# Will this change to a Trainium2 kernel pass its check?

The kernel runs 3 model parts in a row (glmedge, zamba, falcon3) on the 8 cores of one Trainium2 chip. It is written with Tile and Bass and kept as a source tree under src/, which a build step joins into one file. The check builds it, runs it in the instruction-level simulator with the race detector on, and compares the outputs with a reference. The source before the change passes.

## The change

~~~diff
--- a/src/falcon3/setup.py
+++ b/src/falcon3/setup.py
@@ -13,8 +13,11 @@
     for q in range(4):
         quarter = slice(32 * q, 32 * q + 32)
         pool.tensor_copy(t("fold")[quarter, :], t("ident")[quarter, quarter])
-    pool.memset(t("pay3")[:], 0.0)
+    for name in ("pay3", "qall", "y3g"):
+        pool.memset(t(name)[:], 0.0)
+def landing(k):
+    k.pool.memset(k.t("land")[:], 0.0)
 def zeros(k):
-    for name in ("qbd", "pbd", "qall", "y3g", "land"):
-        k.pool.memset(k.t(name)[:], 0.0)
+    k.dve.memset(k.t("qbd")[:], 0.0)
+    k.dve.tick(k.dve.memset(k.t("pbd")[:], 0.0))
 
--- a/src/order1.py
+++ b/src/order1.py
@@ -46,13 +46,13 @@
     x.gather(t("x1g1")[:], t("pay1")[:])
     with section(k, "project2") as do:
         do(ffn.stats, 0)
+        do(project.product, 2)
         do(ffn.gate, 0, 0)
-        do(project.product, 2)
+        do(project.pack, 2)
         do(ffn.up, 0, 0)
-        do(project.pack, 2)
         do(taps.spread)
     x.gather(t("x1g2")[:], t("pay2")[:])
-    issue("loads3", [k.stream.hold("pay0"), *load.ffn(k, "gate", 1), *load.ffn(k, "up", 1), *load.down(k)])
+    issue("loads3", [k.stream.hold("pay0"), *load.ffn(k, "gate", 1), k.stream.hold("pay2"), *load.ffn(k, "up", 1), *load.down(k)])
     issue("loads4", [*load2.first(k), *load2.gate(k)])
     with section(k, "ffn01") as do:
         do(ffn.stats, 1)
--- a/src/order2.py
+++ b/src/order2.py
@@ -33,7 +33,8 @@
         do(inproj.narrow, 1)
         do(taps.columns, 0)
         do(steps.rows, 0)
-        do(steps.values, 0)
+        do(steps.scaled, 0)
+        do(steps.skipped, 0)
         do(inproj.values, 1)
         do(steps.widths, 1)
         do(scan.fades, 0, 0)
@@ -44,6 +45,7 @@
         do(scan.mix, 0, 0)
         do(down.pack, 2)
     x.gather(t("x1g2")[:], t("pay2")[:])
+    setup3.landing(k)
     issue("loads6", [*load3.keys(k, 0), *load3.keys(k, 1)])
     with section(k, "ssm0") as do:
         do(gate.combine, 0)
@@ -52,17 +54,19 @@
         do(gate.turn, 0)
         do(taps.columns, 1)
         do(steps.rows, 1)
-        do(steps.values, 1)
+        do(steps.scaled, 1)
+        do(steps.skipped, 1)
         do(gate.out, 0, 0, 1, 2, 3)
     x.scatter(t("recv0")[:], t("part0")[:])
     x.rows(0, 0, t("res20")[:])
     with section(k, "hand") as do:
+        do(scan.fades, 1, 0)
+        do(scan.links, 1, 0)
         do(inproj.stats, 2)
         do(inproj.narrow, 2)
+        do(setup3.zeros)
         do(inproj.values, 2)
         do(steps.widths, 2)
-        do(scan.fades, 1, 0)
-        do(scan.links, 1, 0)
         do(taps.weigh, 2)
         do(inproj.gate, 2)
         do(gate.leave, 0)
@@ -72,7 +76,6 @@
     x.gather(t("h3g")[:], t("pay3")[:])
     for b in (1, 2):
         x.rows(0, b, t(f"res2{b}")[:])
-    setup3.zeros(k)
     issue("loads7", load3.values(k))
     with section(k, "products3") as do:
         do(scan.mix, 1, 0)
@@ -85,7 +88,8 @@
         do(steps.rows, 2)
         do(scan.fades, 2, 0)
         do(scan.links, 2, 0)
-        do(steps.values, 2)
+        do(steps.scaled, 2)
+        do(steps.skipped, 2)
         do(gate.turn, 1)
         do(qkv3.products)
         do(keys.keys, 1)
--- a/src/zamba/plan.py
+++ b/src/zamba/plan.py
@@ -30,12 +30,12 @@
     a.place("tapped", m.A3 + 7680, [P, c.WIDE])
     a.place("pgT", m.A3 + 9984, [64, 2, 3, P])
     a.place("runT", m.A3 + 11520, [72, 3, P])
-    a.place("vdt", m.A5 + 8192, [P, 3, 8, 64])
     a.place("mT", m.A7, [P, c.OCH, P])
     a.place("step", m.A7 + 1024, [P, 16, 8], F32)
     a.place("dsp", m.A9 + 1024, [P, 3, 24])
     a.place("rsp", m.A9 + 1184, [P, 72])
     a.place("pg", m.A7 + 3072, [P, P])
     for b in range(c.BLOCKS):
+        a.place(f"vdt{b}", m.A5 + 8192 + b * 1024, [P, 8, 64])
         a.place(f"res3{b}", m.A7 + 1536 + b * 512, [P, 256])
 
--- a/src/zamba/scan.py
+++ b/src/zamba/scan.py
@@ -40,7 +40,7 @@
     k.pe.wait(*now.get(f"mask{i}"), *now.get(f"vdt{r}"))
     for h in range(8):
         out = k.acc.f32[:, h * 64 : (h + 1) * 64]
-        mm = k.pe.matmul(out, lhsT=mask[:, h, :], rhs=t("vdt")[:, r, h, :], start=r == h == 0, stop=r == b and h == 7)
+        mm = k.pe.matmul(out, lhsT=mask[:, h, :], rhs=t(f"vdt{r}")[:, h, :], start=r == h == 0, stop=r == b and h == 7)
     full = k.pe.tick(mm)
     now.post(f"mask{i} read", full)
     now.post("acc", full)
--- a/src/zamba/steps.py
+++ b/src/zamba/steps.py
@@ -46,16 +46,20 @@
     ready = k.dve.tick(k.dve.tensor_copy(k.t("runT")[:, b, :], bank.bf[0:72, 0:P]))
     bank.free(ready)
     now.post(f"runT{b}", ready)
-def values(k, b):
+def wide(a):
+    return a.unsqueeze(2).broadcast_to([P, 8, 64])
+def scaled(k, b):
     t, now = k.t, k.now
+    k.dve.wait(*now.get("val"), *now.get("dt"))
     v = t("val")[:].rearrange("p (h e) -> p h e", h=8)
-    wide = lambda a: a.unsqueeze(2).broadcast_to([P, 8, 64])
-    k.dve.wait(*now.get("val"), *now.get("dt"))
-    ready = k.dve.tick(k.dve.tensor_tensor(t("vdt")[:, b, :, :], v, wide(t("step")[:, 4, :]), ALU.mult))
+    ready = k.dve.tick(k.dve.tensor_tensor(t(f"vdt{b}")[:], v, wide(t("step")[:, 4, :]), ALU.mult))
     now.post("vdt ready", ready)
     now.post(f"vdt{b}", ready)
+def skipped(k, b):
+    t, now = k.t, k.now
     k.pool.wait(*now.get("val"), *now.get("vskip read"))
-    skip = k.pool.tick(k.pool.tensor_tensor(t("vskip")[:].rearrange("p (h e) -> p h e", h=8), v, wide(t("skip")[:]), ALU.mult))
+    v, out = (t(name)[:].rearrange("p (h e) -> p h e", h=8) for name in ("val", "vskip"))
+    skip = k.pool.tick(k.pool.tensor_tensor(out, v, wide(t("skip")[:]), ALU.mult))
     now.post("vskip", skip)
-    now.post("val read", ready, skip)
+    now.post("val read", *now.get(f"vdt{b}"), skip)
 
~~~

## Review

The change moves memsets, splits a tile vdt, adds a hold of pay2 in the load queue and reorders steps inside sections. This call asks which files src/ holds, so that the placement, order and semaphore code can be found.

~~~text
$ wc -l src/*
    1 src/NAME
  206 src/build.py
   47 src/common/arena.py
   39 src/common/consts.py
   23 src/common/ctx.py
   46 src/common/exchange.py
   51 src/common/lanes.py
    2 src/common/loads.py
   15 src/common/norms.py
   31 src/common/partial.py
   19 src/common/payload.py
   15 src/common/plan.py
   35 src/common/stream.py
    8 src/common/types.py
   77 src/falcon3/attend.py
    7 src/falcon3/config.py
   17 src/falcon3/hand.py
   18 src/falcon3/keys.py
   18 src/falcon3/load.py
   17 src/falcon3/out.py
   42 src/falcon3/plan.py
   60 src/falcon3/qkv.py
   19 src/falcon3/setup.py
   59 src/glmedge/attend.py
    9 src/glmedge/config.py
   20 src/glmedge/down.py
   21 src/glmedge/enter.py
   41 src/glmedge/ffn.py
   29 src/glmedge/load.py
   54 src/glmedge/plan.py
   17 src/glmedge/project.py
   54 src/glmedge/qkv.py
   34 src/main.py
   85 src/order1.py
  135 src/order2.py
   36 src/schedule.py
    9 src/zamba/config.py
   40 src/zamba/gate.py
   39 src/zamba/inproj.py
   22 src/zamba/load.py
   40 src/zamba/plan.py
   46 src/zamba/scan.py
   10 src/zamba/setup.py
   60 src/zamba/steps.py
   51 src/zamba/taps.py
 1724 total
~~~

The listing names order1.py, order2.py, zamba/steps.py and falcon3/setup.py among the files of src/. This call asks in which order the sections of order2.py issue their work around the moved setup and scan steps.

~~~text
$ cat -n src/order2.py | sed -n '1,80p'
1	from src.common.lanes import section
2	from src.falcon3 import attend as attend3
3	from src.falcon3 import hand, keys
4	from src.falcon3 import load as load3
5	from src.falcon3 import out as out3
6	from src.falcon3 import qkv as qkv3
7	from src.falcon3 import setup as setup3
8	from src.glmedge import down, ffn
9	from src.zamba import gate, inproj, scan, steps, taps
10	from src.zamba import load as load2
11	def layer2(k):
12	    t, x, issue = k.t, k.exchange, k.stream.issue
13	    with section(k, "down2") as do:
14	        do(inproj.stats, 0)
15	        do(inproj.narrow, 0)
16	        do(down.leave, 1)
17	        do(ffn.turn, 2, 1)
18	        do(inproj.values, 0)
19	        do(steps.widths, 0)
20	        do(taps.weigh, 0)
21	        do(down.product, 2, 0)
22	        do(down.pack, 1)
23	        do(down.product, 2, 1, 2, 3)
24	    x.gather(t("x1g1")[:], t("pay1")[:])
25	    x.scatter(t("recv2")[:, :, 0:256], t("part0")[:, :, 0:256])
26	    setup3.constants(k)
27	    issue("loads5", [k.stream.hold("pay1"), k.stream.hold("part0"), *load2.out(k), *load3.constants(k), *load3.products(k), *load3.out(k)])
28	    with section(k, "first") as do:
29	        do(inproj.gate, 0)
30	        do(steps.sums, 0)
31	        do(taps.shift, 0)
32	        do(inproj.stats, 1)
33	        do(inproj.narrow, 1)
34	        do(taps.columns, 0)
35	        do(steps.rows, 0)
36	        do(steps.values, 0)
37	        do(inproj.values, 1)
38	        do(steps.widths, 1)
39	        do(scan.fades, 0, 0)
40	        do(scan.links, 0, 0)
41	        do(down.leave, 2)
42	        do(taps.weigh, 1)
43	        do(inproj.gate, 1)
44	        do(scan.mix, 0, 0)
45	        do(down.pack, 2)
46	    x.gather(t("x1g2")[:], t("pay2")[:])
47	    issue("loads6", [*load3.keys(k, 0), *load3.keys(k, 1)])
48	    with section(k, "ssm0") as do:
49	        do(gate.combine, 0)
50	        do(steps.sums, 1)
51	        do(taps.shift, 1)
52	        do(gate.turn, 0)
53	        do(taps.columns, 1)
54	        do(steps.rows, 1)
55	        do(steps.values, 1)
56	        do(gate.out, 0, 0, 1, 2, 3)
57	    x.scatter(t("recv0")[:], t("part0")[:])
58	    x.rows(0, 0, t("res20")[:])
59	    with section(k, "hand") as do:
60	        do(inproj.stats, 2)
61	        do(inproj.narrow, 2)
62	        do(inproj.values, 2)
63	        do(steps.widths, 2)
64	        do(scan.fades, 1, 0)
65	        do(scan.links, 1, 0)
66	        do(taps.weigh, 2)
67	        do(inproj.gate, 2)
68	        do(gate.leave, 0)
69	        do(steps.sums, 2)
70	        do(taps.shift, 2)
71	        do(hand.hand)
72	    x.gather(t("h3g")[:], t("pay3")[:])
73	    for b in (1, 2):
74	        x.rows(0, b, t(f"res2{b}")[:])
75	    setup3.zeros(k)
76	    issue("loads7", load3.values(k))
77	    with section(k, "products3") as do:
78	        do(scan.mix, 1, 0)
79	        do(scan.fades, 1, 1)
80	        do(scan.links, 1, 1)
~~~

order2.py shows zeros after the gather into h3g, and the diff shows loads3 after the gather of pay2. Open hazards: overlapping bytes of qall, y3g, land, qbd, pbd; lost waits on val and vdt; hold counts. This call asks how stream.py counts a hold.

~~~text
$ cat -n src/common/stream.py | sed -n '1,35p'
1	RUN = 512
2	class Stream:
3	    DEPTH = 16
4	    def __init__(self, k):
5	        self.k, self.turn = k, 0
6	        self.sems = [k.tc.alloc_semaphore(f"load{i}") for i in range(self.DEPTH)]
7	    def issue(self, name, loads, lane=None, run=RUN):
8	        k, done, landed, held = self.k, {}, {}, []
9	        queue = lane.eng if lane else k.sp
10	        with k.nc.allow_non_contiguous_dma(reason="columns of weights and small constants"):
11	            with k.tc.tile_critical(name=name, done=done):
12	                for tensor, place, source in loads:
13	                    if source is None:
14	                        queue.clobber_nop([queue.lower_ap(place)])
15	                        held.append(k.arena[tensor][:])
16	                        continue
17	                    sem = self.sems[self.turn % self.DEPTH]
18	                    self.turn += 1
19	                    count = landed.get(id(sem), 0)
20	                    if count:
21	                        queue.wait_ge(sem, count)
22	                    for to, of in pieces(place, source, run):
23	                        queue.dma_start(out=to, in_=of).then_inc(sem, 16)
24	                        count += 16
25	                    landed[id(sem)] = count
26	                    done.setdefault((sem, count), []).extend([k.arena[tensor][:], *held])
27	                    held = []
28	    def hold(self, tensor):
29	        place = self.k.arena[tensor][:]
30	        return tensor, place, None
31	def pieces(place, source, run):
32	    width = place.shape[-1]
33	    for first in range(0, width, run):
34	        at = (slice(None),) * (len(place.shape) - 1) + (slice(first, min(first + run, width)),)
35	        yield place[at], source[at]
~~~

A hold issues a clobber_nop on the held tile's place in the load queue and adds the tile to the done entry of the next load. This call asks how a section orders its steps, since setup3.zeros would now be run through do.

~~~text
$ cat -n src/common/lanes.py | sed -n '1,51p'
1	from contextlib import contextmanager
2	class Lane:
3	    def __init__(self, tc, eng, name):
4	        self.eng, self.sem = eng, tc.alloc_semaphore(name)
5	        self.start()
6	    def __getattr__(self, name):
7	        return getattr(self.eng, name)
8	    def start(self):
9	        self.count, self.seen = 0, {}
10	    def tick(self, inst):
11	        inst.then_inc(self.sem, 1)
12	        self.count += 1
13	        return self, self.count
14	    def wait(self, *marks):
15	        for lane, count in filter(None, marks):
16	            if self.seen.get(id(lane), 0) < count:
17	                self.eng.wait_ge(lane.sem, count)
18	                self.seen[id(lane)] = count
19	class Section:
20	    def __init__(self, k):
21	        self.k, self.used, self.ends, self.spans, self.marks = k, {}, {}, {}, {}
22	        self.stage = set()
23	    def post(self, name, *marks):
24	        self.marks[name] = marks
25	    def get(self, name):
26	        return self.marks.get(name, ())
27	    def do(self, stage, *args):
28	        before, self.stage = [lane.count for lane in self.k.lanes], set()
29	        stage(self.k, *args)
30	        for name in self.stage:
31	            span = self.spans.setdefault(name, {})
32	            span.update((i, lane.count) for i, lane in enumerate(self.k.lanes) if lane.count > before[i])
33	    def ends_of(self, name):
34	        if name in self.ends:
35	            return self.ends[name]
36	        span = self.spans.get(name) or {i: lane.count for i, lane in enumerate(self.k.lanes) if lane.count}
37	        return [(self.k.lanes[i], count) for i, count in span.items()]
38	@contextmanager
39	def section(k, name):
40	    for lane in k.lanes:
41	        lane.start()
42	    done, k.now = {}, Section(k)
43	    with k.tc.tile_critical(name=name, done=done):
44	        yield k.now.do
45	        for lane in k.lanes:
46	            if lane.count:
47	                done[lane.sem, lane.count] = []
48	        for tensor, whole in k.now.used.items():
49	            for lane, count in k.now.ends_of(tensor):
50	                done.setdefault((lane.sem, count), []).append(whole)
51	    k.now = None
~~~

This call asks at which offsets the third stage places pay3, qall, y3g, land, qbd and pbd.

~~~text
$ cat -n src/falcon3/plan.py | sed -n '1,42p'
1	from src.common import plan as m
2	from src.common.types import F32, P
3	from src.falcon3 import config as c
4	def place(a):
5	    a.place("w3", m.W_3, [P, c.CHUNKS, 512])
6	    a.place("wo3", m.W_O3, [P, c.CHUNKS, 256])
7	    a.place("vc", m.CACHE_V, [P, c.MINE, 2, c.HD])
8	    for i in range(2):
9	        a.place(f"kc{i}", m.CACHE_K + i * 4096, [P, 4, 2, c.HD])
10	        a.place(f"kT{i}", m.KT + i * 8192, [P, 8, 2, c.PAST])
11	    a.place("qbd", m.W_U2, [P, 2, c.TILES, c.STEP * c.EACH])
12	    a.place("pbd", m.W_U2 + 2176, [P, 2, c.TILES, c.STEP * c.EACH])
13	    a.place("q3g", m.G_3, [c.SEQ, 2, 512])
14	    a.place("m3g", m.G_3 + 8192, [P, 8, 64])
15	    a.place("h3g", m.G_3 + 9216, [P, 8, 80])
16	    a.place("y3g", m.G_3 + 10496, [c.SEQ, 8, 256])
17	    a.place("land", m.A4, [P, 8, 256])
18	    o = m.W_Z2
19	    for i in range(2):
20	        a.place(f"turn{i}", o + i * 3072, [c.SEQ, 6, P], F32)
21	    a.place("qr", o + 6656, [c.SEQ, c.G, 2, P])
22	    a.place("kr", o + 7680, [c.SEQ, 2, P])
23	    a.place("p3", o + 8192, [P, 272], F32)
24	    a.place("p3n", o + 9280, [P, 272])
25	    a.place("mix3", o + 9824, [P, c.HD])
26	    a.place("vn", o + 10336, [c.MINE, c.HD])
27	    a.place("q3s", o + 10848, [c.SEQ, 512])
28	    a.place("y3s", o + 11872, [c.SEQ, 256])
29	    a.place("m3s", o + 12384, [P, 64])
30	    a.place("m3c", o + 12512, [P, c.CHUNKS, c.SEQ])
31	    a.place("q3p", o + 13536, [P, 512])
32	    o = m.A8
33	    a.place("qall", o, [P, 2, c.TILES, 32])
34	    a.place("kTn", o + 1376, [P, 2, c.MINE])
35	    a.place("pTn", o + 1440, [c.MINE, P])
36	    a.place("pay3", o + 512, [P, 80])
37	    a.place("pick", o + 672, [P, c.SEQ])
38	    a.place("half", o + 736, [c.SEQ, c.MINE])
39	    a.place("own", o + 768, [P, c.MINE])
40	    a.place("fold", o + 800, [P, c.SEQ])
41	    a.place("cos3", o + 864, [c.SEQ, P])
42	    a.place("sin3", o + 1120, [c.SEQ, P])
~~~

This call asks at which offsets the second stage places its tiles, among them vdt, val and vskip.

~~~text
$ cat -n src/zamba/plan.py | sed -n '1,40p'
1	from src.common import plan as m
2	from src.common.types import F32, P
3	from src.zamba import config as c
4	def place(a):
5	    a.place("wv2", m.W_U1, [P, c.CHUNKS, c.VAL])
6	    a.place("ws2", m.W_U2, [P, c.CHUNKS, 136])
7	    a.place("wz2", m.W_Z2, [P, c.CHUNKS, c.VAL])
8	    for n in range(4):
9	        a.place(f"wo2{n}", m.W_O2 + n * 4096, [P, c.OCH, 512])
10	    o = m.CONST + 3328
11	    a.place("taps", o, [P, c.TAPS, c.WIDE])
12	    a.place("taps4", m.W_D + 16384, [c.TAPS, c.WIDE])
13	    a.place("rows", o + 5120, [P, 3, 8])
14	    a.place("dtb", o + 5184, [P, 8], F32)
15	    a.place("decay", o + 5216, [P, 8], F32)
16	    a.place("skip", o + 5248, [P, 8], F32)
17	    a.place("m", o + 5376, [P, c.VAL], F32)
18	    a.place("mb", o + 7424, [P, c.VAL])
19	    a.place("link", o + 8448, [P, P])
20	    a.place("u0", m.A6 + 3072, [P, c.WIDE])
21	    a.place("u1", m.A6, [P, c.WIDE])
22	    a.place("sz0", m.A6 + 6144, [P, c.VAL])
23	    a.place("sz1", m.A3 + 8960, [P, c.VAL])
24	    a.place("val", m.A6 + 1536, [P, c.VAL])
25	    a.place("vskip", m.A6 + 4608, [P, c.VAL])
26	    for i in range(2):
27	        a.place(f"tapped{i}", m.A3 + i * 3840, [P, c.TAPS - 1, c.WIDE])
28	        a.place(f"fade{i}", m.A5 + i * 2048, [P, 8, P])
29	        a.place(f"mask{i}", m.A5 + 4096 + i * 2048, [P, 8, P])
30	    a.place("tapped", m.A3 + 7680, [P, c.WIDE])
31	    a.place("pgT", m.A3 + 9984, [64, 2, 3, P])
32	    a.place("runT", m.A3 + 11520, [72, 3, P])
33	    a.place("vdt", m.A5 + 8192, [P, 3, 8, 64])
34	    a.place("mT", m.A7, [P, c.OCH, P])
35	    a.place("step", m.A7 + 1024, [P, 16, 8], F32)
36	    a.place("dsp", m.A9 + 1024, [P, 3, 24])
37	    a.place("rsp", m.A9 + 1184, [P, 72])
38	    a.place("pg", m.A7 + 3072, [P, P])
39	    for b in range(c.BLOCKS):
40	        a.place(f"res3{b}", m.A7 + 1536 + b * 512, [P, 256])
~~~

This call asks at which offsets the first stage places its tiles, for overlap with those of the second and third stage.

~~~text
$ cat -n src/glmedge/plan.py | sed -n '1,54p'
1	from src.common import plan as m
2	from src.common.types import F32, P
3	from src.glmedge import config as c
4	def place(a):
5	    a.place("wo1", m.W_O1, [P, c.CHUNKS, c.SLICE])
6	    for i, at in enumerate((m.A2, m.A2 + 4096, m.W_D)):
7	        a.place(f"hT{i}", at, [P, c.CHUNKS, P])
8	    for i in range(2):
9	        a.place(f"wqkv{i}", m.W_QKV + i * 8192, [P, c.CHUNKS // 2, c.QKV])
10	        a.place(f"wg{i}", m.W_G + i * 12288, [P, c.CHUNKS, 384])
11	        a.place(f"wu{i}", m.W_U + i * 12288, [P, c.CHUNKS, 384])
12	    for n in range(4):
13	        a.place(f"wd{n}", m.W_D + n * 6144, [P, c.FCH, 512])
14	    for b in range(c.BLOCKS):
15	        a.place(f"in{b}", m.W_U1 + b * 4096, [P, c.D])
16	        a.place(f"recv{b}", m.A1 + b * 4352, [P, 8, 272])
17	        a.place(f"mixg{b}", m.A3 + b * 4096, [P, 8, 2, P])
18	        a.place(f"x1g{b}", m.A4 + b * 4352, [P, 8, 272])
19	        a.place(f"mixs{b}", m.A8 + b * 512, [P, 2, P])
20	        a.place(f"pay{b}", m.A8 + 1536 + b * 544, [P, 272])
21	    for i in range(2):
22	        a.place(f"part{i}", m.A2 + i * 4352, [P, 8, 272])
23	        a.place(f"sil{i}", m.A6 + i * 768, [P, 384])
24	        a.place(f"hid{i}", m.A6 + 1536 + i * 1536, [P, c.FF])
25	        a.place(f"hidT{i}", m.A6 + 4608 + i * 1536, [P, c.FCH, P])
26	    o = m.A5
27	    a.place("qkT", o, [P, 3, 3, P])
28	    a.place("v1", o + 2304, [P, 3, P])
29	    a.place("qkb0", o + 3072, [P, 3, P])
30	    a.place("qkb1", m.W_U1 + 13056, [P, 3, P])
31	    a.place("rot0", m.W_U1 + 12288, [P, 3, 64], F32)
32	    a.place("rot1", o + 3840, [P, 3, 64], F32)
33	    a.place("rot2", o + 4608, [P, 3, 32, 2], F32)
34	    for i, at in enumerate((o + 5376, m.A6)):
35	        a.place(f"prob{i}", at, [P, 2, 384], F32)
36	        a.place(f"probn{i}", at + 3072, [P, 2, 384])
37	        a.place(f"probT{i}", at + 4608, [P, 2, 3, P])
38	    a.place("x_sl", m.A7, [P, 3, c.SLICE])
39	    for b in range(c.BLOCKS):
40	        a.place(f"res1{b}", m.A7 + 1536 + b * 1024, [P, c.SLICE], F32)
41	        a.place(f"res2{b}", m.A7 + 4608 + b * 512, [P, c.SLICE])
42	    s = m.A8 + 3168
43	    for i, name in enumerate([f"r{n}{b}" for n in range(1, 5) for b in range(3)] + ["soft0", "soft1", "ss4", "r5", "soft3"]):
44	        a.place(name, s + 32 * i, [P, 8], F32)
45	    a.place("gains", s + 544, [P, 32], F32)
46	    for i in range(2):
47	        a.place(f"xb{i}", s + 672 + i * 512, [P, c.SLICE])
48	    a.place("tree", m.CACHE_K, [P, 4, 256], F32)
49	    a.place("graw", s + 2720, [32, P])
50	    a.place("cos1", s + 2976, [P, 3, 32])
51	    a.place("sin1", s + 3168, [P, 3, 32])
52	    a.place("cos2", m.A9 + 1024, [P, 3, 64])
53	    a.place("junk", m.A9, [P, 512])
54	    a.place("wide", m.A4 + 8704, [P, c.D])
~~~

Offsets are relative to bases such as A4, A8, G_3. This call asks for the values of those bases.

~~~text
$ cat -n src/common/plan.py | sed -n '1,15p'
1	W_QKV, W_O1, W_G, W_U, W_D, W_U1, W_U2 = 0, 16384, 24576, 49152, 73728, 98304, 114688
2	W_Z2, W_O2, W_3, KT = W_QKV, W_G, W_G + 16384, W_G + 32768
3	CACHE_V, CACHE_K, W_O3 = W_U1, W_O1, W_D + 16384
4	G_3 = W_D
5	CONST = 119296
6	A1 = CONST + 12288
7	A2 = A1 + 13056
8	A3 = A2 + 8704
9	A4 = A3 + 13056
10	A5 = A4 + 13056
11	A6 = A5 + 11520
12	A7 = A6 + 7680
13	A8 = A7 + 6144
14	A9 = A8 + 6528
15	END = 212_800
~~~

This call asks which tiles steps.py reads and writes around values, val, vskip, dt and vdt.

~~~text
$ cat -n src/zamba/steps.py | sed -n '1,60p'
1	from src.common.types import ACTF, ALU, P, X
2	def split(k, parts, src, rest, *marks):
3	    for i, part in enumerate(parts):
4	        k.dve.wait(*marks)
5	        done = k.dve.tick(k.dve.tensor_copy(part, src))
6	        if i < 2:
7	            k.dve.wait(done)
8	            done = k.dve.tick(k.dve.tensor_tensor(rest[i], src, part, ALU.subtract))
9	            src, marks = rest[i], (done,)
10	    return done
11	def widths(k, b):
12	    t, now, s = k.t, k.now, k.t("step")
13	    x, below, e, log, dt, dec, r0, r1 = (s[:, i, :] for i in range(8))
14	    k.dve.wait(*now.get("step"), *now.get("vdt ready"))
15	    lower = k.dve.tick(k.dve.scalar_tensor_tensor(below, x, -1.0, x, ALU.mult, ALU.min))
16	    k.act.preload_act_table_set("natural_log_exp_and_others")
17	    k.act.wait(lower)
18	    exp = k.act.tick(k.act.activation(e, below, ACTF.Exp))
19	    k.act.wait(exp)
20	    ln = k.act.tick(k.act.activation(log, e, ACTF.Ln, bias=1.0))
21	    k.dve.wait(ln)
22	    wide = k.dve.tick(k.dve.scalar_tensor_tensor(dt, x, 0.0, log, ALU.max, ALU.add))
23	    now.post("step read", wide)
24	    k.dve.wait(wide)
25	    dec_ready = k.dve.tick(k.dve.tensor_tensor(dec, dt, t("decay")[:], ALU.mult))
26	    dsp = t("dsp")
27	    now.post("dt", wide)
28	    now.post(f"dsp{b}", split(k, [dsp[:, b, 8 * i : 8 * i + 8] for i in range(3)], dec, (r0, r1), dec_ready))
29	def sums(k, b):
30	    t, now, bank = k.t, k.now, k.tr.hold(k.pe)
31	    k.pe.wait(*now.get(f"dsp{b}"))
32	    for i in range(b + 1):
33	        mm = k.pe.matmul(bank.f32[:, 0:24], lhsT=t("ones" if i < b else "upper")[:], rhs=t("dsp")[:, i, :], start=i == 0, stop=i == b)
34	    full = k.pe.tick(mm)
35	    s, rsp = t("step"), t("rsp")
36	    k.dve.wait(full, *now.get("rsp read"))
37	    run = k.dve.tick(k.dve.reduce_sum(s[:, 8, :], bank.f32[:, 0:24].rearrange("p (s h) -> p h s", s=3), X))
38	    bank.free(run)
39	    now.post("rsp", split(k, [rsp[:, 32 * i : 32 * i + 8] for i in range(3)], s[:, 8, :], (s[:, 6, :], s[:, 7, :]), run))
40	def rows(k, b):
41	    now, bank = k.now, k.tr.hold(k.pe)
42	    k.pe.wait(*now.get("rsp"))
43	    full = k.pe.tick(k.pe.transpose(bank.bf[0:72, 0:P], k.t("rsp")[:], k.t("ident")[:]))
44	    now.post("rsp read", full)
45	    k.dve.wait(full)
46	    ready = k.dve.tick(k.dve.tensor_copy(k.t("runT")[:, b, :], bank.bf[0:72, 0:P]))
47	    bank.free(ready)
48	    now.post(f"runT{b}", ready)
49	def values(k, b):
50	    t, now = k.t, k.now
51	    v = t("val")[:].rearrange("p (h e) -> p h e", h=8)
52	    wide = lambda a: a.unsqueeze(2).broadcast_to([P, 8, 64])
53	    k.dve.wait(*now.get("val"), *now.get("dt"))
54	    ready = k.dve.tick(k.dve.tensor_tensor(t("vdt")[:, b, :, :], v, wide(t("step")[:, 4, :]), ALU.mult))
55	    now.post("vdt ready", ready)
56	    now.post(f"vdt{b}", ready)
57	    k.pool.wait(*now.get("val"), *now.get("vskip read"))
58	    skip = k.pool.tick(k.pool.tensor_tensor(t("vskip")[:].rearrange("p (h e) -> p h e", h=8), v, wide(t("skip")[:]), ALU.mult))
59	    now.post("vskip", skip)
60	    now.post("val read", ready, skip)
~~~

This call asks which tiles and marks inproj.py uses for stats, narrow, values and gate.

~~~text
$ cat -n src/zamba/inproj.py | sed -n '1,39p'
1	from src.common import norms
2	from src.common.types import ACTF, ALU, P
3	from src.zamba import config as c
4	def stats(k, b):
5	    r = k.t(f"r3{b}")[:, 0:1]
6	    k.now.post(f"r3{b}", norms.gathered(k, r, k.t(f"x1g{b}")[:, :, 256:258], c.D, c.EPS))
7	def product(k, b, name, n):
8	    x, w, bank = k.t(f"x1g{b}"), k.t(name), k.mm.hold(k.pe)
9	    for ch in range(c.CHUNKS):
10	        j = ch % 2 * P
11	        mm = k.pe.matmul(bank.f32[:, 0:n], lhsT=x[:, ch // 2, j : j + P], rhs=w[:, ch, :], start=ch == 0, stop=ch == c.CHUNKS - 1)
12	    full = k.pe.tick(mm)
13	    k.last(name, full)
14	    k.last(f"x1g{b}", full, *k.now.get(f"r3{b}"))
15	    return bank, full
16	def narrow(k, b):
17	    t, now, r = k.t, k.now, k.t(f"r3{b}")[:, 0:1]
18	    bank, full = product(k, b, "ws2", 136)
19	    k.dve.wait(full, *now.get(f"r3{b}"), *now.get("step read"))
20	    ready = k.dve.tick(k.dve.scalar_tensor_tensor(t("step")[:, 0, :], bank.f32[:, 128:136], r, t("dtb")[:], ALU.mult, ALU.add))
21	    now.post("step", ready)
22	    k.act.wait(ready, *now.get(f"u{b % 2} read"))
23	    ready = k.act.tick(k.act.activation(t(f"u{b % 2}")[:, c.VAL : c.WIDE], bank.f32[:, 0:128], ACTF.Copy, scale=r))
24	    bank.free(ready)
25	    now.post(f"u{b % 2} narrow", ready)
26	def values(k, b):
27	    bank, full = product(k, b, "wv2", c.VAL)
28	    k.act.wait(full, *k.now.get(f"r3{b}"), *k.now.get(f"u{b % 2} read"))
29	    r = k.t(f"r3{b}")[:, 0:1]
30	    ready = k.act.tick(k.act.activation(k.t(f"u{b % 2}")[:, 0 : c.VAL], bank.f32, ACTF.Copy, scale=r))
31	    bank.free(ready)
32	    k.now.post(f"u{b % 2} wide", ready)
33	def gate(k, b):
34	    bank, full = product(k, b, "wz2", c.VAL)
35	    k.act.wait(full, *k.now.get(f"r3{b}"), *k.now.get(f"sz{b % 2} read"))
36	    r = k.t(f"r3{b}")[:, 0:1]
37	    ready = k.act.tick(k.act.activation(k.t(f"sz{b % 2}")[:], bank.f32, ACTF.Silu, scale=r))
38	    bank.free(ready)
39	    k.now.post(f"sz{b % 2}", ready)
~~~

The bytes of ws2 and of qbd plus pbd start at one base W_U2, and zeros now runs inside hand after narrow(2), whose dve wait covers the full mark. For the hold of pay2, this call asks where the docs describe tile_critical, its done argument, and clobber_nop.

~~~text
$ grep -rnE 'tile_critical|clobber_nop|done=' docs
(library or docs, not printed)
~~~

The grep in docs pointed to programming-models/02-tile.md lines 118 to 180, on critical sections, done and clobber_nop. This call asks whether a hold in the middle of loads3 can block the queue or lose a wait.

~~~text
$ cat -n docs/trainium-docs/programming-models/02-tile.md | sed -n '133,184p'
(library or docs, not printed)
~~~

Tile page on sections with done=: Tile holds back each instruction in the body until the work issued before the section on that instruction's own tensors is done, and at the edges of the body it also orders aliases, tensors that alloc_sbuf_tensor_at placed on shared bytes under different names. No hazard was seen to fire; TILES in falcon3/config.py was not read.

## Verdict

1. zeros moves into hand. qbd and pbd lie at W_U2, each 2176 bytes, and ws2 there takes 16 * 136 * 2 = 4352 bytes. Tile does not order aliases inside a body, so this weighs most. inproj.py line 19 makes dve wait for the last ws2 matmul of narrow(2); the memsets follow on dve, so it closes.
2. land covers A4 to A4 + 4096, inside x1g0. Its last listed reader is inproj.gate(0) in section first, ahead of landing; Tile orders aliases across sections. Closed.
3. y3g at W_D + 10496 shares bytes with wd1 and wd2. down.product(2) in down2 precedes constants. qall at A8 shares bytes with mixs0; its end rests on TILES, likely 4, unread.
4. vdt splits into three tiles of 1024 bytes at the same addresses. scaled posts vdt{b}; skipped joins it with its own mark for val read; mix waits for vdt{r}. Closed.
5. The hold of pay2 makes the queue wait for a gather issued before it, which needs no load of loads3. No cycle was found; loads5 uses the same pattern with pay1.

Forecast: passes.

## The check

~~~text
tile_stack_glmedge_zamba_falcon3.py: 43 modules, 1573 lines
Relative error of output 0 in the simulator: 4.263e-03
Relative error of output 1 in the simulator: 6.478e-03
Relative error of output 2 in the simulator: 7.307e-03
1 passed
~~~

## What the pass rests on

The check passed, so the closed hazards held in the run. The question is whether the shared bytes of ws2 and qbd plus pbd rest on the dve wait of narrow(2): this patch puts both memsets on pool, whose lane no line of narrow or values makes wait for ws2's matmuls.

Inside section hand, Tile does not order the aliases ws2 and qbd or pbd, which share 4352 bytes at W_U2. What guards them is that zeros runs on dve behind narrow(2), where inproj.py line 19 makes dve wait for the last matmul that reads ws2. With both memsets on pool at the same place in the section, no read line makes pool wait for that matmul, so the kernel should fail with an unordered write to bytes that PE reads.

~~~diff
--- a/src/falcon3/setup.py
+++ b/src/falcon3/setup.py
@@ -18,6 +18,6 @@
 def landing(k):
     k.pool.memset(k.t("land")[:], 0.0)
 def zeros(k):
-    k.dve.memset(k.t("qbd")[:], 0.0)
-    k.dve.tick(k.dve.memset(k.t("pbd")[:], 0.0))
+    k.pool.memset(k.t("qbd")[:], 0.0)
+    k.pool.tick(k.pool.memset(k.t("pbd")[:], 0.0))
 
~~~

The kernel builds and the run fails at the pool memset of qbd or pbd against the ws2 matmuls of narrow(2): likely a data race from the race detector, else the conflicting-bytes check on ws2.

~~~text
tile_stack_glmedge_zamba_falcon3.py: 43 modules, 1573 lines
E   concourse.bass_interp.WorkerRaceCondition: Worker process crashed during simulation: 3 (exit code 1), 4 (exit code 1), 5 (exit code 1), 6 (exit code 1)
E   Worker 3 raised bass_rust.RaceCondition: Single-core race (core 2)
E   WRITE(timed_kernel/qbd_245) without proper synchronization with prior op READ(timed_kernel/ws2_197) which is PE instruction #684, but this WRITE is only synchronized with PE instructions through #683.
E   Prior Instruction I-2506 :  PE Matmult wait:S[DMAHOSTGEN0_88]>=64 out=[dt.float32@bank2_set:[[512, 128], [1, 136]]] in=[dt.bfloat16@timed_kernel/ws2_197_set:[[2176, 128], [1, 136]], dt.bfloat16@timed_kernel/x1g2_138_set:[[2176, 128], [1, 128]]] start_tensor_calc=True stop_tensor_calc=False tile_size=(128, 128) tile_position=(0, 0)  layer=timed_kernel
E   Current Instruction I-2527 :  PL Memset wait:S[DVE_88]>=3 out=[dt.bfloat16@timed_kernel/qbd_245_set:[[1088, 128], [1, 1088]]] mode=Const constant=0  layer=timed_kernel
E   Prior READ AP: PhysicalAccessPattern(ap=[[2176, 128], [1, 136]], offset=0, dtype=dt.bfloat16, dynamic_ap_info=None, memref='timed_kernel/ws2_197', memsetref='timed_kernel/ws2_197_set', shape_register=None, bass_ap=None)
E   Current WRITE AP: PhysicalAccessPattern(ap=[[1088, 128], [1, 1088]], offset=0, dtype=dt.bfloat16, dynamic_ap_info=None, memref='timed_kernel/qbd_245', memsetref='timed_kernel/qbd_245_set', shape_register=None, bass_ap=None)
E   Shadow view of prior READ:752
E   Shadow view of current WRITE:1002
E   Prior Instruction Traceback:
E     File "test_sim_stack_glmedge_zamba_falcon3.py", line 1161, in test_tile_stack_glmedge_zamba_falcon3
E       _rtest()
E     File "test_sim_stack_glmedge_zamba_falcon3.py", line 867, in test_tile_stack_glmedge_zamba_falcon3
E       _ret = tile_stack_glmedge_zamba_falcon3_kernel(tc, ins, outs)
E     File "src/main.py:34, in tile_stack_glmedge_zamba_falcon3_kernel
E       schedule__run(common_ctx__Ctx(tc, ins, outs, stack))
E     File "src/schedule.py:17, in schedule__run
E       order2__layer2(k)
E     File "src/order2.py:66, in order2__layer2
E       do(zamba_inproj__narrow, 2)
E     File "src/common/lanes.py:29, in do
E       stage(self.k, *args)
E     File "src/zamba/inproj.py:18, in zamba_inproj__narrow
E       bank, full = zamba_inproj__product(k, b, "ws2", 136)
E     File "src/zamba/inproj.py:11, in zamba_inproj__product
E       mm = k.pe.matmul(bank.f32[:, 0:n], lhsT=x[:, ch // 2, j : j + common_types__P], rhs=w[:, ch, :], start=ch == 0, stop=ch == zamba_config__CHUNKS - 1)
E   Current Instruction Traceback:
E     File "test_sim_stack_glmedge_zamba_falcon3.py", line 1161, in test_tile_stack_glmedge_zamba_falcon3
E       _rtest()
E     File "test_sim_stack_glmedge_zamba_falcon3.py", line 867, in test_tile_stack_glmedge_zamba_falcon3
E       _ret = tile_stack_glmedge_zamba_falcon3_kernel(tc, ins, outs)
E     File "src/main.py:34, in tile_stack_glmedge_zamba_falcon3_kernel
E       schedule__run(common_ctx__Ctx(tc, ins, outs, stack))
E     File "src/schedule.py:17, in schedule__run
E       order2__layer2(k)
E     File "src/order2.py:67, in order2__layer2
E       do(falcon3_setup__zeros)
E     File "src/common/lanes.py:29, in do
E       stage(self.k, *args)
E     File "src/falcon3/setup.py:21, in falcon3_setup__zeros
E       k.pool.memset(k.t("qbd")[:], 0.0)
E   caused by RuntimeError: in instruction I-2527: OpDebugInfo(OpDebugInfoData { op_name: None, tensorizer_id: None, filename: Some("tile_stack_glmedge_zamba_falcon3.py"), lineno: Some(1012), bass_funcname: Some("falcon3_setup__zeros"), kernel_name: Some("test_tile_stack_glmedge_zamba_falcon3:timed_kernel"), 
E   (The other workers' errors are in this exception's `raised`, and on stderr.)
1 failed
~~~

## Why

In src/falcon3/plan.py and src/zamba/plan.py, qbd and pbd lie on the bytes of ws2 at W_U2. The change moves their memsets into section hand, behind narrow(2), and onto dve. In src/zamba/inproj.py, line 19 makes dve wait for the tick of the last ws2 matmul, so both memsets follow those reads. With the memsets on pool at the same place, the check reported a RaceCondition: the qbd write was synchronized with PE instructions through #683, while the ws2 read was #684. The runs do not isolate the other parts of the change.

In these runs, zeroing the bytes of ws2 held inside section hand on dve behind its wait for narrow(2)'s matmuls, and raced inside it on pool.

Read before the verdict: src/order2.py:1-80, src/common/stream.py:1-35, src/common/lanes.py:1-51, src/falcon3/plan.py:1-42, src/zamba/plan.py:1-40, src/glmedge/plan.py:1-54, src/common/plan.py:1-15, src/zamba/steps.py:1-60, src/zamba/inproj.py:1-39, docs/trainium-docs/programming-models/02-tile.md:133-184.
